# Will this change to a Trainium2 kernel pass its check?

The kernel runs 3 model parts in a row (pythia1b, helium, granmoe) on the 8 cores of one Trainium2 chip. It is written with Tile and Bass and kept as a source tree under src/, which a build step joins into one file. The check builds it, runs it in the instruction-level simulator with the race detector on, and compares the outputs with a reference. The source before the change passes.

## The change

~~~diff
--- a/src/common/rows.py
+++ b/src/common/rows.py
@@ -12,14 +12,14 @@
     s.frees(there, rows)
 def send(k, dst, src):
     k.x.send_home(dst[:, :, :, :], lambda r: [(dst[:, t, r, :], src[:, t, 0, :]) for t in range(2)])
-def send_tiles(k, rows):
-    k.x.send_home(rows[:], lambda r: [(rows[:, t, j, r], rows[:, t, j, 0]) for t in range(2) for j in range(2)])
 def store(k, engines, stores):
     for _ in k.x.at_home(*engines):
         for queue, rows, out in stores:
             if len(rows.shape) == 3 and len(out.shape) == 2:
                 out = out.rearrange("(t p) n -> p t n", p=Q)
             queue.dma_start(out=out, in_=rows)
+def blocks(queue, tensors, out):
+    return [(queue, rows[:].rearrange("p t r f -> p t (r f)"), out[:, 1024 * j:1024 * j + 1024]) for j, rows in enumerate(tensors)]
 def halves(queues, tensors, out):
     tiles = out.rearrange("(t p) (r j f) -> t p r j f", p=Q, j=2, f=P)
     return [(queues[t], rows[:, t], tiles[t, :, :, j]) for j, rows in enumerate(tensors) for t in range(2)]
--- a/src/helium/plan.py
+++ b/src/helium/plan.py
@@ -19,5 +19,5 @@
         self.part = [a("part", 6144 + 3072 * j, f"h_part{j}", [P, 8, ROWS], BF, (9, 10)) for j in range(2)]
         self.recv = [a("late", 3072 * j, f"h_recv{j}", [P, 8, ROWS], BF, (9, 11)) for j in range(2)]
         self.own = [a("small", 7680 + 384 * j, f"h_own{j}", [P, ROWS], BF, (10, 11)) for j in range(2)]
-        self.rows = a("mlp", 8192, "h_rows", [96, 2, 2, 8, P], BF, (10, 11))
+        self.rows = [a("mlp", 8192 + 4096 * j, f"h_rows{j}", [96, 2, 8, P], BF, (10, 11)) for j in range(2)]
 
--- a/src/schedule.py
+++ b/src/schedule.py
@@ -17,7 +17,7 @@
     k = Kernel(tc, ins, outs)
     setup.place(k)
     k.py, k.he, k.gr = PythiaPlan(k), HeliumPlan(k), GranmoePlan(k)
-    targets = [*k.py.recv[LATE], *k.py.recv[EARLY], *k.py.y, k.gr.y1, *k.he.recv, k.gr.recv, k.he.rows, *k.py.rows[EARLY]]
+    targets = [*k.py.recv[LATE], *k.py.recv[EARLY], *k.py.y, k.gr.y1, *k.he.recv, k.gr.recv, *k.he.rows, *k.py.rows[EARLY]]
     with tc.manual_schedule():
         setup.early(k)
         first_loads(k)
@@ -139,10 +139,13 @@
     k.x.scatter_parts(p.recv[EARLY][0][:], p.part[EARLY][0][:])
     with Section(k) as s:
         k.nc.scalar.preload_act_table(ACT.Sqrt)
-        down.tiles(k, s, EARLY, ODD[1:6])
+        down.tiles(k, s, EARLY, ODD[1:2])
+        helium_rows(k, s, 0)
+        down.tiles(k, s, EARLY, ODD[2:6])
         h, squared = granmoe_norm.rows(k, s)
         root = granmoe_norm.root(k, s, squared)
         there = granmoe_project.emit(k, s, h, root)
+    rows.send(k, he.rows[0], he.rows[0])
     with Section(k) as s:
         down.tiles(k, s, EARLY, ODD[6:7])
         new, _ = granmoe_project.turn(k, s, there)
@@ -152,20 +155,21 @@
     k.x.scatter_parts(p.recv[EARLY][1][:], p.part[EARLY][1][:])
     with Section(k) as s:
         turned = keys.pairs(k, s, range(6))
-        rows.turn(k, s, he.own, (0, 1), he.rows, he.rows[:, :, :, 0], folded)
+        helium_rows(k, s, 1, folded)
+        early = fold.tile(k, s, EARLY, 0)
         wait(k.nc.sync, turned[5])
-    rows.send_tiles(k, he.rows)
+    rows.send(k, he.rows[1], he.rows[1])
+    out = k.outs
+    rows.store(k, [ENG.SP], [(k.nc.sync, p.rows[LATE][:, :, 0], out[0][192:384, 0:256]),
+                            (k.nc.sync, p.late_rows[:, :, 1:8].rearrange("p t r f -> p t (r f)"), out[0][192:384, 256:]),
+                            rows.blocks(k.nc.sync, he.rows, out[1])[0]])
     with Section(k) as s:
         turned += keys.pairs(k, s, range(6, 12))
+        rows.turn(k, s, p.own[EARLY], (0,), p.rows[EARLY][0], p.rows[EARLY][0][:, :, 0])
         there = granmoe_scores.emit(k, s, turned)
-        early = fold.tile(k, s, EARLY, 0)
-        rows.turn(k, s, p.own[EARLY], (0,), p.rows[EARLY][0], p.rows[EARLY][0][:, :, 0], early)
+        folded = fold.tile(k, s, EARLY, 1)
         there = granmoe_mix.turn(k, s, there)
-        folded = fold.tile(k, s, EARLY, 1)
     rows.send(k, p.rows[EARLY][0], p.rows[EARLY][0])
-    out = k.outs[0]
-    rows.store(k, [ENG.SP], [(k.nc.sync, p.rows[LATE][:, :, 0], out[192:384, 0:256]),
-                            (k.nc.sync, p.late_rows[:, :, 1:8].rearrange("p t r f -> p t (r f)"), out[192:384, 256:])])
     with Section(k) as s:
         there = granmoe_mix.values(k, s, there, new)
         output.project(k, s, there)
@@ -173,6 +177,8 @@
     with Section(k) as s:
         rows.turn(k, s, p.own[EARLY], (1,), p.rows[EARLY][1], p.rows[EARLY][1][:, :, 0], folded)
     rows.send(k, p.rows[EARLY][1], p.rows[EARLY][1])
+def helium_rows(k, s, j, *marks):
+    rows.turn(k, s, k.he.own, (j,), k.he.rows[j], k.he.rows[j][:, :, 0], *marks)
 def ends(k):
     p = k.py
     with Section(k) as s:
@@ -180,10 +186,10 @@
         output.finish(k, s)
     k.nc.scalar.dma_start(out=k.outs[2][:, :], in_=k.gr.rows[:])
     seen(k)
-    rows.store(k, [ENG.SP], [(k.nc.sync, k.he.rows[:].rearrange("p t j r f -> p t (j r f)"), k.outs[1][:, :]),
+    rows.store(k, [ENG.SP], [rows.blocks(k.nc.sync, k.he.rows, k.outs[1])[1],
                             *rows.halves([k.nc.sync] * 2, p.rows[EARLY], k.outs[0][0:192, :])])
 def seen(k):
     gr, he, p, sync = k.gr, k.he, k.py, k.nc.sync
-    tensors = [*gr.keys, *gr.v, gr.w_q, gr.w_kv, gr.w_o, gr.angle_row, k.vectors[1].rows, *p.recv[EARLY], *he.recv, gr.y1, he.rows, p.rows[EARLY][0]]
+    tensors = [*gr.keys, *gr.v, gr.w_q, gr.w_kv, gr.w_o, gr.angle_row, k.vectors[1].rows, *p.recv[EARLY], *he.recv, gr.y1, *he.rows, p.rows[EARLY][0]]
     sync.keepalive_nop([sync.lower_ap(t[:]) for t in tensors])
 
~~~

## Review

The change splits he.rows into two tiles, moves their turns and sends, and moves stores. This read asks how src/schedule.py orders the phases before the change.

~~~text
$ cat -n src/schedule.py | sed -n '1,80p'
1	from src.common import rows, setup, warm
2	from src.common.exchange import Exchange
3	from src.common.kernel import Kernel
4	from src.common.names import ACT, ENG
5	from src.common.order import Section, wait
6	from src.granmoe import keys, load as granmoe_load, mix as granmoe_mix, norm as granmoe_norm, output, project as granmoe_project
7	from src.granmoe import rotation, scores as granmoe_scores
8	from src.granmoe.plan import Plan as GranmoePlan
9	from src.helium import down as helium_down, fold as helium_fold, gate, load as helium_load, norm as helium_norm
10	from src.helium.config import LAST
11	from src.helium.plan import Plan as HeliumPlan
12	from src.pythia1b import down, fold, load, mix, norm, project, scores, tables, up
13	from src.pythia1b.config import EARLY, LATE
14	from src.pythia1b.plan import Plan as PythiaPlan
15	EVEN, ODD = range(0, 16, 2), range(1, 16, 2)
16	def run(tc, ins, outs):
17	    k = Kernel(tc, ins, outs)
18	    setup.place(k)
19	    k.py, k.he, k.gr = PythiaPlan(k), HeliumPlan(k), GranmoePlan(k)
20	    targets = [*k.py.recv[LATE], *k.py.recv[EARLY], *k.py.y, k.gr.y1, *k.he.recv, k.gr.recv, k.he.rows, *k.py.rows[EARLY]]
21	    with tc.manual_schedule():
22	        setup.early(k)
23	        first_loads(k)
24	        k.x = Exchange(k, [t[:] for t in targets] + [k.py.late_rows[:, :, :, :]], 17)
25	        first_rows(k)
26	        attention_and_late_rows(k)
27	        late_exchange(k)
28	        helium(k)
29	        granmoe(k)
30	        ends(k)
31	        k.x.close()
32	    k.arena.close()
33	def first_loads(k):
34	    with Section(k) as s:
35	        load.rows(k, s)
36	        k.nc.scalar.preload_act_table(ACT.Sqrt)
37	        k.stream.batch(s, k.small[5], load.angles(k) + granmoe_load.angles(k), k.nc.scalar)
38	        k.stream.batch(s, k.small[0], k.vectors[0].loads(), k.nc.sync)
39	        k.stream.batch(s, k.small[1], k.vectors[1].loads(), k.nc.sync)
40	        wait(k.nc.gpsimd, k.mark["x", 2])
41	        s.frees(k.pool.up(k.nc.gpsimd.memset(k.py.seen[:], 0.0)), k.py.seen)
42	def first_rows(k):
43	    load.own_columns(k)
44	    with Section(k) as s:
45	        for name, marks in zip(("w_k", "w_q", "w_v"), (k.stream.run(s, w) for w in load.projections(k))):
46	            for i, mark in enumerate(marks):
47	                k.mark[name, i] = mark
48	        k.stream.run(s, load.weights(k))
49	        vectors, more = norm.emit(k, s)
50	        project.emit(k, s, vectors, more)
51	def attention_and_late_rows(k):
52	    p = k.py
53	    with Section(k) as s:
54	        k.stream.run(s, helium_load.gate_up(k, 0))
55	        rest = scores.emit(k, s)
56	        up.tiles(k, s, LATE, (0,))
57	        project.turn_values(k, s)
58	        for one in rest:
59	            scores.divide(k, s, *one)
60	        up.tiles(k, s, LATE, (1, 2))
61	        mix.turn(k, s, LATE)
62	        up.tiles(k, s, LATE, (3,))
63	        mix.values(k, s, LATE)
64	        up.tiles(k, s, LATE, (4,))
65	        mix.turn(k, s, EARLY)
66	        up.tiles(k, s, LATE, (5,))
67	        mix.values(k, s, EARLY)
68	        up.tiles(k, s, LATE, (6, 7))
69	        s.frees(k.mark["scores"], p.q, p.k)
70	    with Section(k) as s:
71	        tables.residual(k, s)
72	        rotation.spread(k, s)
73	    rotation.emit(k)
74	    with Section(k) as s:
75	        down.tiles(k, s, LATE, EVEN)
76	    k.x.scatter_parts(p.recv[LATE][0][:], p.part[LATE][0][:])
77	    values = granmoe_load.cache(k, "v")
78	    with Section(k) as s:
79	        wait(k.nc.sync, down.tiles(k, s, LATE, ODD[:4]))
80	        k.stream.run(s, values[:2])
~~~

Lines 20 to 31 give the order of phases, and Exchange takes the targets with a count argument of 17. The rest of src/schedule.py is needed: which sections and sends follow, and where is helium's own shard folded?

~~~text
$ cat -n src/schedule.py | sed -n '80,159p'
80	        k.stream.run(s, values[:2])
81	        down.tiles(k, s, LATE, ODD[4:])
82	    k.x.scatter_parts(p.recv[LATE][1][:], p.part[LATE][1][:])
83	def late_exchange(k):
84	    p = k.py
85	    with Section(k) as s:
86	        up.tiles(k, s, EARLY, (0,))
87	        wait(k.nc.vector, k.mark["hid", EARLY, 0])
88	        fold.tile_on_dve(k, s, LATE, 0)
89	        up.tiles(k, s, EARLY, (1, 2))
90	        wait(k.nc.sync, (k.pe, k.pe.n))
91	        k.stream.run(s, granmoe_load.cache(k, "v")[2:])
92	        up.tiles(k, s, EARLY, (3, 4, 5, 6))
93	        fold.tile(k, s, LATE, 1)
94	    for j in range(2):
95	        k.x.gather_tiles(p.y[j][:], p.own[LATE][j][:])
96	def helium(k):
97	    nc, p = k.nc, k.py
98	    with Section(k) as s:
99	        bank, done = up.product(k, s, EARLY, 7)
100	        gains = helium_norm.gains(k, s, 0)
101	        up.finish(k, s, EARLY, 7, bank, done)
102	        odd_weights(k, s, gains[0], done)
103	        gains += helium_norm.gains(k, s, 1)
104	        nc.scalar.preload_act_table(ACT.Sqrt)
105	        wait(nc.scalar, done)
106	        total = helium_norm.squares(k, s)
107	        roots = []
108	        made = gate.products(k, s, gains, {
109	            6: lambda _: rows.turn(k, s, p.own[LATE], (0, 1), p.rows[LATE], p.rows[LATE][:, :, 0]),
110	            10: lambda _: roots.append(helium_norm.root(k, s, total)),
111	        })
112	        gate.finish(k, s, made, roots[0])
113	    rows.send(k, p.late_rows, p.rows[LATE])
114	    with Section(k) as s:
115	        down.tiles(k, s, EARLY, EVEN)
116	        helium_down.tiles(k, s, range(8))
117	    k.x.scatter_parts(k.he.recv[0][:], k.he.part[0][:])
118	    with Section(k) as s:
119	        helium_down.tiles(k, s, range(8, 16))
120	        output.zeros(k, s)
121	def odd_weights(k, s, here, up_done):
122	    wait(k.nc.sync, here)
123	    marks = k.stream.run(s, helium_load.gate_up(k, 1))
124	    for half in range(2):
125	        k.mark["weights", 8 + 4 * half] = marks[2 * half:2 * half + 2]
126	    for engine in (k.nc.sync, k.nc.gpsimd):
127	        wait(engine, up_done)
128	    k.stream.run(s, helium_load.down(k) + granmoe_load.output(k))
129	    wait(k.nc.sync, keys.pad(k, s))
130	    k.stream.run(s, granmoe_load.cache(k, "k") + granmoe_load.projections(k))
131	def granmoe(k):
132	    p, he = k.py, k.he
133	    with Section(k) as s:
134	        down.tiles(k, s, EARLY, ODD[:1])
135	        warm.fill(k, s, 10)
136	        helium_fold.tile(k, s, 0)
137	    k.x.send(k.gr.y1[:], he.own[0][:, LAST], repeat="R p t -> S p R t")
138	    k.x.scatter_parts(he.recv[1][:], he.part[1][:])
139	    k.x.scatter_parts(p.recv[EARLY][0][:], p.part[EARLY][0][:])
140	    with Section(k) as s:
141	        k.nc.scalar.preload_act_table(ACT.Sqrt)
142	        down.tiles(k, s, EARLY, ODD[1:6])
143	        h, squared = granmoe_norm.rows(k, s)
144	        root = granmoe_norm.root(k, s, squared)
145	        there = granmoe_project.emit(k, s, h, root)
146	    with Section(k) as s:
147	        down.tiles(k, s, EARLY, ODD[6:7])
148	        new, _ = granmoe_project.turn(k, s, there)
149	        down.tiles(k, s, EARLY, ODD[7:])
150	        folded = helium_fold.tile_on_dve(k, s, 1)
151	        helium_fold.arrived(k, s)
152	    k.x.scatter_parts(p.recv[EARLY][1][:], p.part[EARLY][1][:])
153	    with Section(k) as s:
154	        turned = keys.pairs(k, s, range(6))
155	        rows.turn(k, s, he.own, (0, 1), he.rows, he.rows[:, :, :, 0], folded)
156	        wait(k.nc.sync, turned[5])
157	    rows.send_tiles(k, he.rows)
158	    with Section(k) as s:
159	        turned += keys.pairs(k, s, range(6, 12))
~~~

Line 2 of src/schedule.py imports Exchange from src/common/exchange.py; lines 157 and earlier showed the granmoe order. The exchange decides the semaphores and counts of a send. This read asks what semaphores, queues and counts send_home, at_home and scatter_parts use.

~~~text
$ cat -n src/common/exchange.py | sed -n '1,39p'
1	from concourse import bass
2	from concourse.replica_groups import get_cc_xor_peer_info
3	from src.common.names import CORES, ENG
4	ALL = [list(range(CORES))]
5	ARMS = 128
6	class Exchange:
7	    def __init__(self, k, targets, slots):
8	        self.k = k
9	        self.guard = k.tc.collective(replica_groups=ALL, shared_outs=targets, sems=slots)
10	        self.cc = self.guard.__enter__()
11	        self.slot = 0
12	    def close(self):
13	        self.guard.__exit__(None, None, None)
14	    def send(self, dst, src, **pattern):
15	        sem = self.cc.sems[self.slot]
16	        self.slot += 1
17	        inc = self.cc.remote_dma_broadcast_einops(dst, src, remote_sem=sem, **pattern)
18	        self.cc.wait_inc(sem, inc, acquire=[dst])
19	    def scatter_parts(self, dst, src):
20	        self.send(dst, src, rearrange="R p S t -> S p R t")
21	    def gather_tiles(self, dst, src):
22	        self.send(dst, src, repeat="R p t -> S p R t")
23	    def send_home(self, whole, pairs):
24	        sem = self.cc.sems[self.slot]
25	        self.slot += 1
26	        for arm in self.k.tc.SwitchCoreId([ENG.Pool], n=ARMS):
27	            rank = arm.logical % CORES
28	            if rank:
29	                peer = get_cc_xor_peer_info(arm.logical, rank)
30	                to = dict(rid=peer.peer_routing_id, pnc=peer.peer_pid, write_sem=sem.sem)
31	                pieces = [([bass.Src(src)], [bass.Dst(dst, **to)]) for dst, src in pairs(rank)]
32	                self.cc.remote_dma_fused([bass.RemoteDMATransfer(dma_engine_mask=peer.peer_dma_mask, pieces=pieces)])
33	            else:
34	                masks = (get_cc_xor_peer_info(arm.logical + r, r).peer_dma_mask for r in range(1, CORES))
35	                self.cc.wait_inc(sem, sum(mask.bit_count() for mask in masks), acquire=[whole])
36	    def at_home(self, *engines):
37	        for arm in self.k.tc.SwitchCoreId(engines, n=ARMS):
38	            if arm.logical % CORES == 0:
39	                yield
~~~

Exchange.send_home runs a Pool switch: rank nonzero sends, rank 0 calls wait_inc. The turn and the sends are in src/common/rows.py. This read asks which tile shapes rows.turn writes, which bank it uses, and which marks it waits on.

~~~text
$ cat -n src/common/rows.py | sed -n '1,25p'
1	from src.common import evacuate, transpose
2	from src.common.names import P
3	Q = 96
4	def turn(k, s, own, which, rows, out, *marks):
5	    nc, n = k.nc, len(which)
6	    bank = k.banks.next(s)
7	    pairs = [(bank.b[0:Q, P * (n * t + i):P * (n * t + i + 1)], own[j][:, Q * t:Q * (t + 1)]) for t in range(2) for i, j in enumerate(which)]
8	    done = transpose.into(k, bank, pairs, P, *marks)
9	    src = bank.b[0:Q, 0:2 * P * n].rearrange("p (t j f) -> p t j f" if len(out.shape) == 4 else "p (t f) -> p t f", t=2, f=out.shape[-1])
10	    there = evacuate.copy(k, nc.vector, bank, done, out, src)
11	    s.frees(done, *(own[j] for j in which))
12	    s.frees(there, rows)
13	def send(k, dst, src):
14	    k.x.send_home(dst[:, :, :, :], lambda r: [(dst[:, t, r, :], src[:, t, 0, :]) for t in range(2)])
15	def send_tiles(k, rows):
16	    k.x.send_home(rows[:], lambda r: [(rows[:, t, j, r], rows[:, t, j, 0]) for t in range(2) for j in range(2)])
17	def store(k, engines, stores):
18	    for _ in k.x.at_home(*engines):
19	        for queue, rows, out in stores:
20	            if len(rows.shape) == 3 and len(out.shape) == 2:
21	                out = out.rearrange("(t p) n -> p t n", p=Q)
22	            queue.dma_start(out=out, in_=rows)
23	def halves(queues, tensors, out):
24	    tiles = out.rearrange("(t p) (r j f) -> t p r j f", p=Q, j=2, f=P)
25	    return [(queues[t], rows[:, t], tiles[t, :, :, j]) for j, rows in enumerate(tensors) for t in range(2)]
~~~

The change places two h_rows tiles of 4096 bytes from byte 8192 of mlp in src/helium/plan.py. This read asks who else lies in mlp there and for which phases.

~~~text
$ cat -n src/helium/plan.py | sed -n '1,22p'
1	from src.common.names import BF, F32, P
2	from src.helium.config import FF, ROWS, UNITS
3	class Plan:
4	    def __init__(self, k):
5	        a = k.arena.place
6	        self.w_gate = [a("early", 28160 * j, f"w_gate{j}", [P, 8, UNITS], BF, (3, 8)) for j in range(2)]
7	        self.w_up = [a("early", 28160 * j + 14080, f"h_w_up{j}", [P, 8, UNITS], BF, (3, 8)) for j in range(2)]
8	        self.w_down = [a("mlp", 8192 * (1 + i), f"h_w_down{i}", [P, 2, 2048], BF, (8, 9)) for i in range(3)]
9	        self.w_down.append(a("mlp", 32768, "h_w_down3", [P, 1, 2048], BF, (8, 9)))
10	        self.g = [a("early", 56320 + 768 * i, f"g{i}", [P, ROWS], F32, (8, 8)) for i in range(2)]
11	        self.u = [a("early", 57856 + 768 * i, f"u{i}", [P, ROWS], F32, (8, 8)) for i in range(2)]
12	        self.root = a("early", 59392, "root", [P, ROWS], F32, (8, 8))
13	        self.sq = [a("hm", 9216 + 1536 * i, f"sq{i}", [P, 4, ROWS], BF, (8, 8)) for i in range(2)]
14	        self.acc = [a("small", at, f"h_acc{i}", [P, 2, ROWS], F32, (8, 8)) for i, at in enumerate((9472, 1408))]
15	        self.sums = a("small", 11008, "h_sums", [P, ROWS], BF, (8, 8))
16	        self.seen = a("small", 9472, "h_seen", [1, 16], BF, (10, 10))
17	        self.h = [a("part", 3072 * j, f"h{j}", [P, 8, ROWS], BF, (8, 8)) for j in range(2)]
18	        self.hid = [a("hid", 384 * f, f"h_hid{f}", [P, ROWS], BF, (8, 9)) for f in range(len(FF))]
19	        self.part = [a("part", 6144 + 3072 * j, f"h_part{j}", [P, 8, ROWS], BF, (9, 10)) for j in range(2)]
20	        self.recv = [a("late", 3072 * j, f"h_recv{j}", [P, 8, ROWS], BF, (9, 11)) for j in range(2)]
21	        self.own = [a("small", 7680 + 384 * j, f"h_own{j}", [P, ROWS], BF, (10, 11)) for j in range(2)]
22	        self.rows = a("mlp", 8192, "h_rows", [96, 2, 2, 8, P], BF, (10, 11))
~~~

Open hazards: mlp 8192 to 16384 against h_w_down0, and slots. The next hazard is the slot count: Exchange indexes 17 semaphores in turn. Which lines of src/ advance a slot, and do their runs stay within 17 with one more send?

~~~text
$ grep -rnE 'k\.x\.|x\.send|rows\.send|scatter_parts|gather_tiles|at_home' src
src/schedule.py:31:        k.x.close()
src/schedule.py:76:    k.x.scatter_parts(p.recv[LATE][0][:], p.part[LATE][0][:])
src/schedule.py:82:    k.x.scatter_parts(p.recv[LATE][1][:], p.part[LATE][1][:])
src/schedule.py:95:        k.x.gather_tiles(p.y[j][:], p.own[LATE][j][:])
src/schedule.py:113:    rows.send(k, p.late_rows, p.rows[LATE])
src/schedule.py:117:    k.x.scatter_parts(k.he.recv[0][:], k.he.part[0][:])
src/schedule.py:137:    k.x.send(k.gr.y1[:], he.own[0][:, LAST], repeat="R p t -> S p R t")
src/schedule.py:138:    k.x.scatter_parts(he.recv[1][:], he.part[1][:])
src/schedule.py:139:    k.x.scatter_parts(p.recv[EARLY][0][:], p.part[EARLY][0][:])
src/schedule.py:152:    k.x.scatter_parts(p.recv[EARLY][1][:], p.part[EARLY][1][:])
src/schedule.py:157:    rows.send_tiles(k, he.rows)
src/schedule.py:165:    rows.send(k, p.rows[EARLY][0], p.rows[EARLY][0])
src/schedule.py:175:    rows.send(k, p.rows[EARLY][1], p.rows[EARLY][1])
src/common/rows.py:14:    k.x.send_home(dst[:, :, :, :], lambda r: [(dst[:, t, r, :], src[:, t, 0, :]) for t in range(2)])
src/common/rows.py:16:    k.x.send_home(rows[:], lambda r: [(rows[:, t, j, r], rows[:, t, j, 0]) for t in range(2) for j in range(2)])
src/common/rows.py:18:    for _ in k.x.at_home(*engines):
src/common/exchange.py:19:    def scatter_parts(self, dst, src):
src/common/exchange.py:21:    def gather_tiles(self, dst, src):
src/common/exchange.py:36:    def at_home(self, *engines):
src/granmoe/output.py:18:    k.x.send_home(recv[:], lambda r: [(recv[:, r], recv[:, 0])])
~~~

Slots reach 14 of 17 before the change if output.send runs once, and 15 after. Next is src/helium/fold.py, called at schedule lines 136, 150 and 151. Which engines fold he.own[0] and he.own[1], and what does arrived guard?

~~~text
$ cat -n src/helium/fold.py | sed -n '1,22p'
1	from src.common import evacuate, fold
2	from src.common.names import ALU
3	from src.helium.config import ROWS
4	def arrived(k, s):
5	    p = k.he
6	    s.frees(k.pool.up(k.nc.gpsimd.tensor_copy(out=p.seen[:], in_=p.recv[1][0:1, 0, 0:16])), p.seen, p.recv[1])
7	def tile_on_dve(k, s, j):
8	    p = k.he
9	    acc = k.py.acc[0]
10	    done, m = fold.parts_on_dve(k, acc, p.recv[j])
11	    there = k.dve.up(k.nc.vector.tensor_tensor(out=p.own[j][:], in0=acc[:, 0, :], in1=acc[:, 1, :], op=ALU.add), after=m)
12	    s.frees(done, p.recv[j])
13	    s.frees(there, p.own[j], acc)
14	    return there
15	def tile(k, s, j):
16	    p = k.he
17	    bank = k.banks.next(s)
18	    done = fold.parts(k, bank, bank.f[:, 0:ROWS], [p.recv[j][:, r, :] for r in range(8)])
19	    there = evacuate.copy(k, k.nc.vector, bank, done, p.own[j][:], bank.f[:, 0:ROWS])
20	    s.frees(done, p.recv[j])
21	    s.frees(there, p.own[j])
22	    return there
~~~

The fold lines show that arrived copies he.recv[1] on Pool before the old send. Which engines read y1 in src/granmoe/norm.py?

~~~text
$ cat -n src/granmoe/norm.py | sed -n '1,19p'
1	from src.common import rms, setup
2	from src.common.names import ACT, ALU
3	from src.granmoe.config import EPS, K, ROWS
4	def rows(k, s):
5	    nc, p = k.nc, k.gr
6	    squared = k.act.up(nc.scalar.activation(out=p.sq[:], in_=p.y1[:], func=ACT.Square))
7	    gain = setup.columns(k, "granmoe_g_a", K).unsqueeze(2).to_broadcast([128, K, ROWS])
8	    h = k.dve.up(nc.vector.tensor_tensor(out=p.h[:], in0=p.y1[:], in1=gain, op=ALU.mult))
9	    s.frees(h, p.y1, p.h)
10	    s.frees(squared, p.y1)
11	    return h, squared
12	def root(k, s, squared):
13	    p = k.gr
14	    bank = k.banks.next(s)
15	    summed = rms.add_squares(k, bank.f[:, 0:ROWS], [p.sq[:, c, :] for c in range(K)], True, True, bank.free, squared)
16	    there = rms.inverse_root(k, bank, summed, bank.f[:, 0:ROWS], p.root[:], 128 * K, setup.eps_column(k, EPS), ACT.Exp)
17	    s.frees(summed, p.sq)
18	    s.frees(there, p.root)
19	    return there
~~~

ACT and DVE read y1 at lines 6 and 8 of norm.py. The bytes of h_rows0 held h_w_down0 in phases 8 to 9. Which engine reads h_w_down in src/helium/down.py, and do tiles 8 to 15 read h_w_down0?

~~~text
$ cat -n src/helium/down.py | sed -n '1,20p'
1	from src.common import matmul
2	from src.common.names import ALU, P
3	from src.common.order import wait
4	from src.helium.config import FF, ROWS
5	def tile(k, s, d):
6	    nc, p = k.nc, k.he
7	    bank = k.banks.next(s)
8	    pairs = [(p.w_down[f // 2][0:n, f % 2, d * P:(d + 1) * P], p.hid[f][0:n]) for f, n in enumerate(FF)]
9	    done = matmul.group(k, bank, bank.f[:, 0:ROWS], pairs)
10	    row, part = k.py.y[d % 2], p.part[d // 8]
11	    wait(nc.vector, done)
12	    bank.free = k.dve.up(nc.vector.scalar_tensor_tensor(out=part[:, d % 8, :], in0=row[:, d // 2, :], scalar=0.125, in1=bank.f[:, 0:ROWS], op0=ALU.mult, op1=ALU.add))
13	    s.frees(bank.free, part, row)
14	    return done
15	def tiles(k, s, which):
16	    p = k.he
17	    for d in which:
18	        done = tile(k, s, d)
19	    s.frees(done, *p.w_down, *p.hid)
20	    return done
~~~

helium/down.py line 8 shows each helium tile d, 8 to 15 included, reading w_down[0], on bytes of h_rows0. The old send sat behind arrived on Pool. Where in lib/concourse/tile.py is wait_inc described or defined?

~~~text
$ grep -rnE wait_inc lib/concourse/tile.py
(library or docs, not printed)
~~~

The search pointed to lib/concourse/tile.py lines 727 to 797 for wait_inc, whose marker is made through nc.gpsimd.remote_wait_inc at line 797. Does that marker block Pool itself, or does it leave the wait to the readers of acquire?

~~~text
$ cat -n lib/concourse/tile.py | sed -n '727,800p'
(library or docs, not printed)
~~~

By tile.py lines 745 to 746 the marker itself executes nothing by default; the calls in src/common/exchange.py take slots of cc.sems and pass no block_collective, so their markers do not execute as a Pool wait. Later reads and writes of the acquire buffers, among others, wait for the arrivals. Which instructions of src/ run on Pool, and does any in granmoe_project.emit or down.tiles tie Pool to y1 before the new send?

~~~text
$ grep -rnE 'gpsimd|k\.pool\b|ENG\.Pool' src
src/schedule.py:40:        wait(k.nc.gpsimd, k.mark["x", 2])
src/schedule.py:41:        s.frees(k.pool.up(k.nc.gpsimd.memset(k.py.seen[:], 0.0)), k.py.seen)
src/schedule.py:126:    for engine in (k.nc.sync, k.nc.gpsimd):
src/common/constants.py:3:    nc.gpsimd.memset(t, 1.0)
src/common/constants.py:5:    nc.gpsimd.affine_select(out=t, in_=t, pattern=[[-1, n]], compare_op=ALU.is_equal, fill=0.0, base=0, channel_multiplier=1)
src/common/constants.py:7:    nc.gpsimd.memset(t, 0.0)
src/common/constants.py:8:    nc.gpsimd.affine_select(out=t, in_=t, pattern=[[-1, 2 * rows]], compare_op=ALU.is_ge, fill=-(2.0**100), base=0, channel_multiplier=1)
src/common/constants.py:10:    nc.gpsimd.memset(t, 0.0)
src/common/constants.py:12:    nc.gpsimd.affine_select(out=t, in_=t, pattern=[[-1, n]], compare_op=ALU.not_equal, fill=-1.0, base=-half, channel_multiplier=1)
src/common/constants.py:13:    nc.gpsimd.affine_select(out=t, in_=t, pattern=[[-1, n]], compare_op=ALU.not_equal, fill=1.0, base=half, channel_multiplier=1)
src/common/exchange.py:26:        for arm in self.k.tc.SwitchCoreId([ENG.Pool], n=ARMS):
src/pythia1b/load.py:12:    p, pool = k.py, k.nc.gpsimd
src/pythia1b/rotary.py:11:    wait(nc.gpsimd, there, angles, k.mark.get("turned"))
src/pythia1b/rotary.py:12:    own = k.pool.up(nc.gpsimd.tensor_tensor(out=p.turn[:, 0, :], in0=t[0:TURNED, 0, :], in1=p.cos[:], op=ALU.mult))
src/pythia1b/rotary.py:15:    wait(nc.gpsimd, own, bank.free)
src/pythia1b/rotary.py:16:    k.mark["turned"] = k.pool.up(nc.gpsimd.tensor_tensor(out=t[0:TURNED, 0, :], in0=p.turn[:, 0, :], in1=p.turn[:, 1, :], op=ALU.add))
src/granmoe/rotation.py:13:    nc.gpsimd.memset(p.sel[:], 0.0)
src/granmoe/rotation.py:14:    nc.gpsimd.memset(p.swp[:], 0.0)
src/granmoe/rotation.py:19:                nc.gpsimd.affine_select(out=out, in_=out, pattern=[[-1, hi - lo]], compare_op=ALU.not_equal, fill=fill, base=base - 64 * g, channel_multiplier=1)
src/granmoe/rotation.py:22:        nc.gpsimd.tensor_tensor(out=blocks, in0=blocks, in1=p.angles[:, 32 * i:32 * i + 32].unsqueeze(1).to_broadcast([P, 8, 32]), op=ALU.mult)
src/granmoe/rotation.py:23:    nc.gpsimd.tensor_tensor(out=p.rot[:, 2, :], in0=p.sel[:, 0, :], in1=p.swp[:, 0, :], op=ALU.add)
src/granmoe/rotation.py:24:    nc.gpsimd.tensor_tensor(out=p.sel[:], in0=p.sel[:], in1=p.swp[:], op=ALU.add)
src/granmoe/rotation.py:25:    nc.gpsimd.tensor_scalar_mul(p.rot[:, 0:2, :], p.sel[:], SCALE)
src/granmoe/keys.py:19:    there = k.pool.up(k.nc.gpsimd.memset(t[64:128], 0.0))
src/helium/fold.py:6:    s.frees(k.pool.up(k.nc.gpsimd.tensor_copy(out=p.seen[:], in_=p.recv[1][0:1, 0, 0:16])), p.seen, p.recv[1])
~~~

The Pool list shows no Pool instruction in granmoe/norm.py, project.py or down.py, so helium/fold.py line 6 is the late Pool read, behind the new send. Does the early h_rows0 send overtake home's reads of h_w_down0?

## Verdict

1. The change splits h_rows in two and sends h_rows0 behind the section of schedule lines 140 to 145, ahead of arrived.
2. Memory: helium/plan.py line 22 puts h_rows at mlp 8192; h_rows0 takes 2*8*128*2 = 4096 bytes, inside h_w_down0 (line 8). helium/down.py line 8 reads w_down[0] for every d, so home's PE still reads it in tiles 8 to 15 (schedule line 119).
3. Before: the send needed own[1], folded from recv[1] (fold.py lines 7 to 14), and arrived read recv[1] on Pool. Home sends part[1] only after tiles 8 to 15, so both ordered the remote write.
4. Now: the send needs own[0], folded from recv[0]. Home sends part[0] at schedule line 117, before tiles 8 to 15. The wait_inc markers of src/common/exchange.py, on slots of cc.sems and without block_collective, execute nothing themselves (tile.py lines 745 to 746). y1 is read by ACT and DVE (norm.py lines 6 and 8), after helium_rows(0), whose mark releases the send. The Pool grep shows no y1 reader. This is the weightiest risk: likely unordered.
5. Slots: thirteen before plus output.send make 14, now 15, under 17 (the loop at line 94 counts twice). Layout: blocks writes columns 1024*j, as before.
6. Open: the SP order of the moved store was not traced through; it is weighed as less likely to fail.

Forecast: data race.

## The check

~~~text
tile_stack_pythia1b_helium_granmoe.py: 49 modules, 1532 lines
E   concourse.bass_interp.WorkerRaceCondition: Worker process crashed during simulation: 1 (exit code 1)
E   Worker 1 raised bass_rust.RaceCondition: Multi-core race on timed_kernel/h_rows0_228: prior op issued by core 0, current op issued by core 3 (detected on core 0)
E   WRITE(timed_kernel/h_rows0_228) without proper synchronization with prior op READ(timed_kernel/h_w_down0_198) which is core 0 PE instruction #1065, but this WRITE is only synchronized with core 0 PE instructions through #1043.
E   Prior Instruction I-2399 :  PE Matmult wait:S[dve]>=198 out=[dt.float32@bank7_set:[[512, 128], [1, 192]]] in=[dt.bfloat16@timed_kernel/h_hid0_215_set:[[192, 128], [1, 192]], dt.bfloat16@timed_kernel/h_w_down0_198_set+1408:[[4096, 128], [1, 128]]] start_tensor_calc=True stop_tensor_calc=False tile_size=(128, 128) tile_position=(0, 0)  layer=timed_kernel
E   Current Instruction I-2625 :  PL RemoteDMAHostgenTriggerAnt wait:S[monotonic_255]>=R[Pool_monotonic_255_cnt] out=[dt.bfloat16@timed_kernel/h_rows0_228_set+384:[[2048, 96], [1, 128]], dt.bfloat16@timed_kernel/h_rows0_228_set+1408:[[2048, 96], [1, 128]]] in=[dt.bfloat16@timed_kernel/h_rows0_228_set:[[2048, 96], [1, 128]], dt.bfloat16@timed_kernel/h_rows0_228_set+1024:[[2048, 96], [1, 128]]] local_sem_update=SyncUpdate(sync_type='semaphore', id=140, ant_name='DMAHOSTGEN2_88', update_mode='sem-add-imm', update_value=16, update_reg=None) dma_engine_masks=[65535, 65535] alu_ops=[0, 0] n_srcs=[1, 1] n_dsts=[1, 1] dst_core_ids=[4, 4] dst_routing_ids=[0, 0] dst_write_sems=[640, 128] dst_write_sem_names=['', 'collective_9_88'] src_core_ids=[256, 256] src_read_sems=[256, 256] src_read_sem_names=['', '']  layer=timed_kernel
E   Prior READ AP: PhysicalAccessPattern(ap=[[4096, 128], [1, 128]], offset=1408, dtype=dt.bfloat16, dynamic_ap_info=None, memref='timed_kernel/h_w_down0_198', memsetref='timed_kernel/h_w_down0_198_set', shape_register=None, bass_ap=None)
E   Current WRITE AP: PhysicalAccessPattern(ap=[[2048, 96], [1, 128]], offset=1408, dtype=dt.bfloat16, dynamic_ap_info=None, memref='timed_kernel/h_rows0_228', memsetref='timed_kernel/h_rows0_228_set', shape_register=None, bass_ap=None)
E   Shadow view of prior READ:640
E   Shadow view of current WRITE:1414
E   Prior Instruction Traceback:
E     File "test_sim_stack_pythia1b_helium_granmoe.py", line 1161, in test_tile_stack_pythia1b_helium_granmoe
E       _rtest()
E     File "test_sim_stack_pythia1b_helium_granmoe.py", line 867, in test_tile_stack_pythia1b_helium_granmoe
E       _ret = tile_stack_pythia1b_helium_granmoe_kernel(tc, ins, outs)
E     File "src/main.py:15, in tile_stack_pythia1b_helium_granmoe_kernel
E       schedule__run(tc, ins, outs)
E     File "src/schedule.py:28, in schedule__run
E       schedule__helium(k)
E     File "src/schedule.py:119, in schedule__helium
E       helium_down__tiles(k, s, range(8, 16))
E     File "src/helium/down.py:18, in helium_down__tiles
E       done = helium_down__tile(k, s, d)
E     File "src/helium/down.py:9, in helium_down__tile
E       done = common_matmul__group(k, bank, bank.f[:, 0:helium_config__ROWS], pairs)
E     File "src/common/matmul.py:7, in common_matmul__group
E       inst = nc.tensor.matmul(out, lhsT=left, rhs=right, start=i == 0, stop=i == last)
E   Current Instruction Traceback:
E     File "test_sim_stack_pythia1b_helium_granmoe.py", line 1161, in test_tile_stack_pythia1b_helium_granmoe
E       _rtest()
E     File "test_sim_stack_pythia1b_helium_granmoe.py", line 867, in test_tile_stack_pythia1b_helium_granmoe
E       _ret = tile_stack_pythia1b_helium_granmoe_kernel(tc, ins, outs)
E     File "src/main.py:15, in tile_stack_pythia1b_helium_granmoe_kernel
E       schedule__run(tc, ins, outs)
E     File "src/schedule.py:29, in schedule__run
E       schedule__granmoe(k)
E     File "src/schedule.py:148, in schedule__granmoe
E       common_rows__send(k, he.rows[0], he.rows[0])
E     File "src/common/rows.py:14, in common_rows__send
E       k.x.send_home(dst[:, :, :, :], lambda r: [(dst[:, t, r, :], src[:, t, 0, :]) for t in range(2)])
E     File "src/common/exchange.py:32, in send_home
...
E     File "concourse/tile.py", line 1191, in remote_dma_fused
E     File "concourse/bass.py", line 778, in checked
1 failed
~~~

## Finding the cause

The result names a race on h_rows0 between core 3's Pool send and core 0's PE read of h_w_down0, as feared. The cure likely rests on y1 from core 0 being behind its fold. Does common/fold.py run parts on PE?

~~~text
$ cat -n src/common/fold.py | sed -n '1,8p'
1	from src.common import matmul
2	from src.common.names import ALU
3	def parts(k, bank, out, parts_, *marks):
4	    return matmul.group(k, bank, out, [(k.use(k.ident)[:], part) for part in parts_], *marks)
5	def parts_on_dve(k, acc, recv):
6	    nc = k.nc
7	    first = k.dve.up(nc.vector.tensor_tensor(out=acc[:], in0=recv[:, 0:4, :], in1=recv[:, 4:8, :], op=ALU.add))
8	    return first, k.dve.up(nc.vector.tensor_tensor(out=acc[:, 0:2, :], in0=acc[:, 0:2, :], in1=acc[:, 2:4, :], op=ALU.add), after=first)
~~~

The section that sends h_rows0 must be seen as it now stands. Where do helium_rows, granmoe_norm.rows and the send lie in src/schedule.py?

~~~text
$ cat -n src/schedule.py | sed -n '131,182p'
131	def granmoe(k):
132	    p, he = k.py, k.he
133	    with Section(k) as s:
134	        down.tiles(k, s, EARLY, ODD[:1])
135	        warm.fill(k, s, 10)
136	        helium_fold.tile(k, s, 0)
137	    k.x.send(k.gr.y1[:], he.own[0][:, LAST], repeat="R p t -> S p R t")
138	    k.x.scatter_parts(he.recv[1][:], he.part[1][:])
139	    k.x.scatter_parts(p.recv[EARLY][0][:], p.part[EARLY][0][:])
140	    with Section(k) as s:
141	        k.nc.scalar.preload_act_table(ACT.Sqrt)
142	        down.tiles(k, s, EARLY, ODD[1:2])
143	        helium_rows(k, s, 0)
144	        down.tiles(k, s, EARLY, ODD[2:6])
145	        h, squared = granmoe_norm.rows(k, s)
146	        root = granmoe_norm.root(k, s, squared)
147	        there = granmoe_project.emit(k, s, h, root)
148	    rows.send(k, he.rows[0], he.rows[0])
149	    with Section(k) as s:
150	        down.tiles(k, s, EARLY, ODD[6:7])
151	        new, _ = granmoe_project.turn(k, s, there)
152	        down.tiles(k, s, EARLY, ODD[7:])
153	        folded = helium_fold.tile_on_dve(k, s, 1)
154	        helium_fold.arrived(k, s)
155	    k.x.scatter_parts(p.recv[EARLY][1][:], p.part[EARLY][1][:])
156	    with Section(k) as s:
157	        turned = keys.pairs(k, s, range(6))
158	        helium_rows(k, s, 1, folded)
159	        early = fold.tile(k, s, EARLY, 0)
160	        wait(k.nc.sync, turned[5])
161	    rows.send(k, he.rows[1], he.rows[1])
162	    out = k.outs
163	    rows.store(k, [ENG.SP], [(k.nc.sync, p.rows[LATE][:, :, 0], out[0][192:384, 0:256]),
164	                            (k.nc.sync, p.late_rows[:, :, 1:8].rearrange("p t r f -> p t (r f)"), out[0][192:384, 256:]),
165	                            rows.blocks(k.nc.sync, he.rows, out[1])[0]])
166	    with Section(k) as s:
167	        turned += keys.pairs(k, s, range(6, 12))
168	        rows.turn(k, s, p.own[EARLY], (0,), p.rows[EARLY][0], p.rows[EARLY][0][:, :, 0])
169	        there = granmoe_scores.emit(k, s, turned)
170	        folded = fold.tile(k, s, EARLY, 1)
171	        there = granmoe_mix.turn(k, s, there)
172	    rows.send(k, p.rows[EARLY][0], p.rows[EARLY][0])
173	    with Section(k) as s:
174	        there = granmoe_mix.values(k, s, there, new)
175	        output.project(k, s, there)
176	    output.send(k)
177	    with Section(k) as s:
178	        rows.turn(k, s, p.own[EARLY], (1,), p.rows[EARLY][1], p.rows[EARLY][1][:, :, 0], folded)
179	    rows.send(k, p.rows[EARLY][1], p.rows[EARLY][1])
180	def helium_rows(k, s, j, *marks):
181	    rows.turn(k, s, k.he.own, (j,), k.he.rows[j], k.he.rows[j][:, :, 0], *marks)
182	def ends(k):
~~~

A move of the turn behind granmoe_norm.rows must leave the banks sound. What does src/common/banks.py hand out in next?

~~~text
$ cat -n src/common/banks.py | sed -n '1,22p'
1	from src.common.names import BF, F32, P
2	class Bank:
3	    def __init__(self, nc, i):
4	        self.tensor = nc.alloc_psum_tensor(f"bank{i}", [P, 512], F32)
5	        self.f = self.tensor[:]
6	        self.b = self.tensor[:].bitcast(BF)
7	        self.free = None
8	class Banks:
9	    def __init__(self, nc):
10	        self.ring = [Bank(nc, i) for i in range(8)]
11	        self.turn = 0
12	    def next(self, section):
13	        bank = self.ring[self.turn % len(self.ring)]
14	        self.turn += 1
15	        section.banks[bank.tensor.name] = bank
16	        return bank
17	    def hold(self, section, n):
18	        held = [self.next(section) for _ in range(n)]
19	        self.ring, self.turn = [bank for bank in self.ring if bank not in held], 0
20	        return held
21	    def release(self, held):
22	        self.ring, self.turn = self.ring + held, 0
~~~

schedule.py line 143 puts the turn ahead of line 145, where y1 is read; common/fold.py line 4 runs matmul.group, and banks.next hands banks round a ring. Does moving the turn behind granmoe_norm.rows remove the race on h_rows0?

The message names a write to h_rows0 by core 3's Pool send (schedule.py line 148) against core 0's PE read of h_w_down0, instruction 1065, from helium_down.tiles at line 119; the write is ordered through 1043. h_rows0 lies at mlp 8192, inside h_w_down0. Line 143 of the change turns own[0] before granmoe_norm.rows at line 145. own[0] needs recv[0] alone, and core 0 sends part[0] at line 117, before tiles 8 to 15. The send waits for the turn's DVE copy, which no arrival from after those tiles precedes. Previously it waited for own[1], hence for recv[1]. Core 0's y1 send (line 137) follows its fold of own[0], which comes behind those tiles on PE; DVE reads y1 in norm.py line 8, so a turn behind that read inherits the order.

~~~diff
--- a/src/schedule.py
+++ b/src/schedule.py
@@ -139,10 +139,9 @@
     k.x.scatter_parts(p.recv[EARLY][0][:], p.part[EARLY][0][:])
     with Section(k) as s:
         k.nc.scalar.preload_act_table(ACT.Sqrt)
-        down.tiles(k, s, EARLY, ODD[1:2])
+        down.tiles(k, s, EARLY, ODD[1:6])
+        h, squared = granmoe_norm.rows(k, s)
         helium_rows(k, s, 0)
-        down.tiles(k, s, EARLY, ODD[2:6])
-        h, squared = granmoe_norm.rows(k, s)
         root = granmoe_norm.root(k, s, squared)
         there = granmoe_project.emit(k, s, h, root)
     rows.send(k, he.rows[0], he.rows[0])
~~~

The check likely passes: the copy into h_rows0 then stands behind the DVE read of y1, so each send of h_rows0 follows core 0's last read of h_w_down0. The first half still leaves before the second. The moved SP store is the part least examined.

~~~text
tile_stack_pythia1b_helium_granmoe.py: 49 modules, 1531 lines
Relative error of output 0 in the simulator: 3.685e-03
Relative error of output 1 in the simulator: 4.546e-03
Relative error of output 2 in the simulator: 4.608e-03
1 passed
~~~

The fix was run again with one part left out at a time (lines of the changed kernel):
- src/schedule.py:142: needed; without it: E   NameError: name 'squared' is not defined
- src/schedule.py:144: needed; without it: E   concourse.bass_interp.WorkerRaceCondition: Worker process crashed during simulation: 1 (exit code 1), 2 (exit code 1), 7 (exit code 1), 8 (exit code 1)

## Why

In the changed src/schedule.py, helium_rows(k, s, 0) stood ahead of granmoe_norm.rows, and its DVE copy into h_rows0 released the send. Its source own[0] is folded from recv[0]; core 0 sends part[0] before helium_down tiles 8 to 15, which read h_w_down0 on the same bytes. The RaceCondition shows core 3's write to h_rows0 synchronized with core 0's PE through instruction 1043, but the read was 1065. Core 0 sends y1 from own[0], folded after those tiles. With the turn behind granmoe_norm.rows, where DVE reads y1, the check passed. The patch also moved it behind down.tiles ODD[2:6], so the runs do not isolate the y1 read.

In these runs, the send raced when its copy stood ahead of both the y1 read and the fold of recv[1]; in the versions that passed, each h_rows copy stood behind at least one.

Read before the verdict: src/schedule.py:1-80, src/schedule.py:80-159, src/common/exchange.py:1-39, src/common/rows.py:1-25, src/helium/plan.py:1-22, src/helium/fold.py:1-22, src/granmoe/norm.py:1-19, src/helium/down.py:1-20, lib/concourse/tile.py:727-800.
